# Will this change to a Trainium2 kernel pass its check?

The kernel runs 3 model parts in a row (tinystar, lstm, stablelm) on the 8 cores of one Trainium2 chip. It is written with Tile and Bass and kept as a source tree under src/, which a build step joins into one file. The check builds it, runs it in the instruction-level simulator with the race detector on, and compares the outputs with a reference. The source before the change passes.

## The change

~~~diff
--- a/src/tinystar/ffn.py
+++ b/src/tinystar/ffn.py
@@ -4,7 +4,7 @@
 from src.common.warm import warm
 from src.tinystar.config import B_M, B_UP, BLOCKS, D, EPS, G_M, KT, PARTS, UT
 from src.tinystar.project import normed
-GROUPS = ((0, 0, 4), (0, 4, 5), (0, 8, 0), (1, 0, 1), (1, 4, 4), (1, 8, 5))
+UP_BANKS = (4, 5, 0, 1, 4, 5)
 def chain(s, out, lhs, weights, part, ready, stop):
     n = 6 * len(weights)
     for k in range(n):
@@ -37,31 +37,25 @@
     norm.finish_stats(s, p, EPS)
     s.pe.wait(s.dve, s.dve.n)
     awake(3)
-def up(s, arena, p, l, weights):
-    nc, groups, counts = s.lanes.nc, [], {}
-    for g, (side, first, bank) in enumerate(GROUPS):
-        if g >= 4:
-            s.pe.wait(s.act, groups[g - 4])
-        ht = (p.ht, p.htx[l])[side]
-        for i in range(4):
-            t = first + i
-            w = weights[t // 6][:, :, t % 6::6]
+def up(s, arena, p, l, weights, side, counts):
+    nc, ht = s.lanes.nc, (p.ht, p.htx[l])[side]
+    for g, bank in enumerate(UP_BANKS[3 * side:3 * side + 3]):
+        if side and g:
+            s.pe.wait(s.act, counts[0, 4 * g - 1])
+        for t in range(4 * g, 4 * g + 4):
+            i, w = t % 4, weights[t // 6][:, :, t % 6::6]
             for k in range(KT):
                 last = nc.tensor.matmul(arena.bank(bank)[:, i * P:(i + 1) * P], lhsT=w[:, k, :], rhs=ht[:, k, :], start=k == 0, stop=k == KT - 1)
         n = s.pe.mark(last)
-        if side:
-            if first:
-                p.slots.free(s, weights[first // 4 - 1])
-            else:
-                arrived = n
+        first = n if g == 0 else first
+        if side and g:
+            p.slots.free(s, weights[g - 1])
         s.act.wait(s.pe, n)
-        for i in range(4):
-            t = first + i
-            n = s.act.mark(nc.scalar.activation(p.hid[:, side, t, :], arena.bank(bank)[:, i * P:(i + 1) * P], Act.Gelu_apprx_tanh,
-                                                bias=p.vec[l][:, B_UP + t:B_UP + t + 1]))
-            counts[side, t] = n
-        groups.append(n)
-    return counts, arrived
+        for t in range(4 * g, 4 * g + 4):
+            i = t % 4
+            counts[side, t] = s.act.mark(nc.scalar.activation(p.hid[:, side, t, :], arena.bank(bank)[:, i * P:(i + 1) * P], Act.Gelu_apprx_tanh,
+                                                              bias=p.vec[l][:, B_UP + t:B_UP + t + 1]))
+    return first
 def others(s, arena, p, weights, counts):
     for h, (cols, lane) in enumerate(zip(PARTS, (s.act, s.dve))):
         out = arena.bank(6 + h)[:, 0:cols.stop - cols.start]
@@ -92,9 +86,11 @@
     with Section(lanes, f"up{l}") as s:
         if beside:
             beside(s)
-        counts, arrived = up(s, arena, p, l, ups)
+        counts = {}
+        up(s, arena, p, l, ups, 0, counts)
+        own(s, arena, c, p, l, p.hid[:, 0], downs, D, 1, lambda k: s.pe.wait(s.act, counts[0, k]), False)
+        arrived = up(s, arena, p, l, ups, 1, counts)
         s.hand(s.act, p.hid)
-        own(s, arena, c, p, l, p.hid[:, 0], downs, D, 1, lambda k: s.pe.wait(s.act, counts[0, k]), False)
         others(s, arena, p, downs, counts)
         s.done(s.pe, p.ht, p.htx[l], *downs, p.hid, p.rows[l], c.ones, *pairs)
         s.done(s.act, p.vec[l], pairs[0], pairs[2], pairs[3])
--- a/src/tinystar/project.py
+++ b/src/tinystar/project.py
@@ -1,6 +1,7 @@
 from src.common import norm
 from src.common.order import Section
 from src.common.types import P, Act, Alu
+from src.common.warm import warm
 from src.tinystar.config import B_A, B_KV, B_Q, E, G_A, HEADS, KT, PARTS, PER, ROWS, SCALE
 def normed(s, arena, c, p, l, gain, bias):
     vec = p.vec[l]
@@ -45,7 +46,6 @@
             s.give(2 + n, lane)
             s.done(lane, arena.pairs[1 + n // 2])
         counts.append(ready)
-    p.slots.free(s, w)
     s.done(s.pe, p.ht, *arena.pairs[1:])
     s.done(s.dve, p.qt, p.vec[l])
     s.done(s.act, p.qt, p.vec[l])
@@ -57,7 +57,10 @@
         s.done(s.dve, p.mv, p.xn, *p.x)
         keys_values(s, arena, p, l, tiles)
         s.done(s.pe, p.xn, c.ident)
-        counts = queries(s, arena, p, l, p.slots.take(), tiles)
+        w = p.slots.take()
+        counts = queries(s, arena, p, l, w, tiles)
+        warm(s, arena, 0, c.ident[:], w[:, 0, 0:512], 7)
+        p.slots.free(s, w)
         c.table(s, Act.Exp)
         s.sp.wait(s.pe, counts[2])
         stream.pump(s, loads)
--- a/src/tinystar/start.py
+++ b/src/tinystar/start.py
@@ -1,6 +1,7 @@
 from src.common import moves, norm
 from src.common.order import Section
 from src.common.types import F32, P, Alu
+from src.common.warm import warm
 from src.tinystar import load
 from src.tinystar.config import E, EPS, NEG, PARTS, ROWS
 def gaps(nc, gap):
@@ -34,6 +35,9 @@
         stream.pump(s, 2)
         c.load_core(s)
         rows_beyond(s, p)
+        s.pe.wait(s.dve, s.dve.n - 2)
+        warm(s, arena, 0, c.ident[E:P, :], p.qt[E:P, 0, :], 8)
+        s.done(s.pe, p.qt)
         norm.stats(s, [p.tokens[:, part] for part in PARTS], p, EPS)
         for part, x in zip(PARTS, p.x):
             moves.copy(s, s.act, x[:], p.tokens[:, part])
~~~

## Review

The change adds two warm calls, moves a free of the weight slot and splits up into two sides. Which files does src/ hold, and how large is the tree around ffn.py, project.py and start.py?

~~~text
$ wc -l src/*
    1 src/NAME
  206 src/build.py
   38 src/common/arena.py
   35 src/common/consts.py
   37 src/common/exchange.py
   15 src/common/moves.py
   28 src/common/norm.py
   76 src/common/order.py
   42 src/common/stream.py
    6 src/common/types.py
    7 src/common/warm.py
  129 src/duet.py
   62 src/lstm/cell.py
    6 src/lstm/config.py
   18 src/lstm/load.py
   35 src/lstm/plan.py
   41 src/lstm/project.py
   38 src/lstm/start.py
   25 src/lstm/steps.py
   10 src/main.py
   25 src/outputs.py
   51 src/schedule.py
  143 src/stablelm/attend.py
   11 src/stablelm/config.py
   88 src/stablelm/heads.py
   17 src/stablelm/keys.py
   42 src/stablelm/load.py
   16 src/stablelm/output.py
   55 src/stablelm/plan.py
  168 src/tinystar/attend.py
   16 src/tinystar/config.py
  118 src/tinystar/ffn.py
   17 src/tinystar/layers.py
   54 src/tinystar/load.py
   46 src/tinystar/plan.py
   65 src/tinystar/project.py
   61 src/tinystar/start.py
 1848 total
~~~

The listing answered it: 1848 lines, with warm.py 7 lines, order.py 76, start.py 61, project.py 65 and ffn.py 118. What does Section do with wait, mark, hand and done in order.py?

~~~text
$ cat -n src/common/order.py | sed -n '1,76p'
1	class Lane:
2	    def __init__(self, engine, sem):
3	        self.engine, self.sem, self.n, self.seen = engine, sem, 0, {}
4	    def mark(self, inst, by=1):
5	        inst.then_inc(self.sem, by)
6	        self.n += by
7	        return self.n
8	    def wait(self, other, n):
9	        if n > self.seen.get(other, 0):
10	            self.engine.wait_ge(other.sem, n)
11	            self.seen[other] = n
12	    def wait_self(self):
13	        self.wait(self, self.n)
14	class Lanes:
15	    def __init__(self, tc, dmas):
16	        nc = tc.nc
17	        self.tc, self.nc = tc, nc
18	        self.spare = [tc.alloc_semaphore(f"dma{i}") for i in range(dmas)]
19	        self.pe = Lane(nc.tensor, tc.alloc_semaphore("lane_pe"))
20	        self.act = Lane(nc.scalar, tc.alloc_semaphore("lane_act"))
21	        self.dve = Lane(nc.vector, tc.alloc_semaphore("lane_dve"))
22	        self.pool = Lane(nc.gpsimd, tc.alloc_semaphore("lane_pool"))
23	        self.sp = Lane(nc.sync, None)
24	        self.dmas = []
25	    def dma(self):
26	        lane = Lane(None, self.spare.pop(0))
27	        self.dmas.append(lane)
28	        return lane
29	class Section:
30	    def __init__(self, lanes, name):
31	        self.lanes, self.name, self.keys, self.credits, self.arrivals = lanes, name, {}, {}, {}
32	        self.ends, self.hands, self.banks = {}, [], {}
33	        self.pe, self.act, self.dve, self.pool, self.sp = lanes.pe, lanes.act, lanes.dve, lanes.pool, lanes.sp
34	    def _all(self):
35	        return [self.pe, self.act, self.dve, self.pool, self.sp, *self.lanes.dmas]
36	    def __enter__(self):
37	        for lane in self._all():
38	            lane.n, lane.seen = 0, {}
39	        self.guard = self.lanes.tc.tile_critical(name=self.name, done=self.keys)
40	        self.guard.__enter__()
41	        return self
42	    def done(self, lane, *tensors):
43	        self.banks.update({(lane, t.name): (lane.n, t) for t in tensors if t.name.startswith("banks")})
44	        self.ends.setdefault(lane, {}).update((t.name, t) for t in tensors if not t.name.startswith("banks"))
45	    def hand(self, lane, *tensors, skip=0):
46	        self.hands.append((lane, lane.n + skip, tensors))
47	    def alone(self, c, lane, *tensors):
48	        self.hand(lane, *tensors)
49	        lane.mark(lane.engine.copy(c.spark[:], c.minus_half[:]) if lane is self.act else lane.engine.engine_nop())
50	    def early(self, lane, *tensors):
51	        lane.engine.clobber_nop([lane.engine.lower_ap(t[:]) for t in tensors])
52	    def give(self, what, lane, n=None):
53	        self.credits.setdefault(what, []).append((lane, lane.n if n is None else n))
54	    def claim(self, lane, *what):
55	        for one in what:
56	            for other, n in self.credits.pop(one, ()):
57	                lane.wait(other, n)
58	    def arrived(self, lane, tensor):
59	        for dma, n in self.arrivals.get(tensor.name, ()):
60	            lane.wait(dma, n)
61	    def load(self, lane, out, in_, *tensors, engine=None, run=None):
62	        cap = {"max_dma_last_dim": run} if run else {}
63	        n = lane.mark((engine or self.lanes.nc.sync).dma_start(out=out, in_=in_, **cap), 16)
64	        if tensors:
65	            self.done(lane, *tensors)
66	        return n
67	    def __exit__(self, *args):
68	        if args[0] is None:
69	            for (lane, _), (n, bank) in self.banks.items():
70	                self.keys.setdefault((lane.sem, n), []).append(bank[:])
71	            for lane, n, tensors in self.hands:
72	                self.keys.setdefault((lane.sem, min(n, lane.n)), []).extend(t[:] for t in tensors)
73	            for lane in self._all():
74	                if lane.n:
75	                    self.keys.setdefault((lane.sem, lane.n), []).extend(t[:] for t in self.ends.get(lane, {}).values())
76	        return self.guard.__exit__(*args)
~~~

The listing shows start.py with 61 lines, and the change puts a warm there with a wait on the DVE count less two. What instructions surround that place, and which lane writes p.qt?

~~~text
$ cat -n src/tinystar/start.py | sed -n '1,61p'
1	from src.common import moves, norm
2	from src.common.order import Section
3	from src.common.types import F32, P, Alu
4	from src.tinystar import load
5	from src.tinystar.config import E, EPS, NEG, PARTS, ROWS
6	def gaps(nc, gap):
7	    for g in range(P // ROWS):
8	        nc.gpsimd.iota(gap[ROWS * g:ROWS * (g + 1), :], [[-128, 2], [-1, 8], [-8, 16]], base=0, channel_multiplier=8,
9	                       allow_small_or_imprecise_dtypes=True)
10	def rows_beyond(s, p):
11	    nc = s.lanes.nc
12	    s.dve.mark(nc.vector.memset(p.qt[E:P, :, :], 0.0))
13	    s.dve.mark(nc.vector.memset(p.kt[E:P, :, :], 1.0))
14	    s.dve.mark(nc.vector.memset(p.vt[:, :, E:], 1.0))
15	    s.done(s.dve, p.qt, p.kt, p.vt)
16	def masks(s, arena, c, p, gap):
17	    nc = s.lanes.nc
18	    s.dve.mark(nc.vector.tensor_scalar(gap[:], gap[:], c.core[:, 0:1], 0.0, Alu.add, Alu.is_ge))
19	    s.dve.wait_self()
20	    n = s.dve.mark(nc.vector.tensor_scalar(p.mask[:], gap[:], 1.0, -NEG, Alu.subtract, Alu.mult))
21	    s.pe.wait(s.dve, n)
22	    ps = arena.bank16(6)[:, 0:2 * P]
23	    n = moves.turn(s, c, ps, [p.mask[:, j * P:(j + 1) * P] for j in range(2)])
24	    moves.copy_after(s, s.act, p.maskt[:].rearrange("p j n -> p (j n)"), ps, (s.pe, n))
25	    s.done(s.dve, gap, p.mask, c.core)
26	    s.done(s.act, p.maskt, arena.pairs[3])
27	    s.done(s.pe, arena.pairs[3])
28	def run(lanes, arena, c, p, stream, ins, vectors):
29	    nc = lanes.nc
30	    gap = arena.region("act", skip=36 * 1024).take("gap", [P, 2 * P], F32)
31	    gaps(nc, gap)
32	    with Section(lanes, "start") as s:
33	        load.first_vectors(s, ins, p, 0, vectors, nc.scalar)
34	        stream.pump(s, 2)
35	        c.load_core(s)
36	        rows_beyond(s, p)
37	        norm.stats(s, [p.tokens[:, part] for part in PARTS], p, EPS)
38	        for part, x in zip(PARTS, p.x):
39	            moves.copy(s, s.act, x[:], p.tokens[:, part])
40	        s.done(s.act, p.tokens, *p.x)
41	        s.done(s.dve, p.tokens)
42	        load.first_columns(s, arena, c, p, 0, 4, vectors)
43	        s.done(s.pe, arena.pairs[2], c.ident)
44	        s.done(s.dve, arena.pairs[2])
45	    return gap
46	def later(lanes, arena, c, p, ins, gap, vectors):
47	    with Section(lanes, "masks") as s:
48	        masks(s, arena, c, p, gap)
49	        load.other_vectors(s, ins, p, 0, vectors)
50	        load.first_vectors(s, ins, p, 1, vectors)
51	        load.other_vectors(s, ins, p, 1, vectors)
52	        s.done(s.pe, p.mask, c.ident)
53	def second_vectors(lanes, arena, c, p):
54	    with Section(lanes, "vectors") as s:
55	        load.other_columns(s, p, 0)
56	        load.other_columns(s, p, 1)
57	        load.first_columns(s, arena, c, p, 1, 5, Arrived())
58	        s.done(s.pe, arena.pairs[2], c.ident)
59	        s.done(s.dve, arena.pairs[2])
60	class Arrived:
61	    n = 0
~~~

The listing shows warm.py with 7 lines, which both new calls use. Which bank does warm write, with what operands, and does it mark or wait on anything?

~~~text
$ cat -n src/common/warm.py | sed -n '1,7p'
1	def warm(s, arena, bank, lhs, rhs, n):
2	    s.claim(s.pe, bank)
3	    for _ in range(n):
4	        last = s.lanes.nc.tensor.matmul(arena.bank(bank), lhsT=lhs, rhs=rhs, start=True, stop=True)
5	    if n:
6	        s.pe.mark(last)
7	        s.done(s.pe, arena.pairs[bank // 2])
~~~

The listing shows ffn.py with 118 lines, the file changed most. How do up, own and others order the engines and banks?

~~~text
$ cat -n src/tinystar/ffn.py | sed -n '1,80p'
1	from src.common import moves, norm
2	from src.common.order import Section
3	from src.common.types import P, Act, Alu
4	from src.common.warm import warm
5	from src.tinystar.config import B_M, B_UP, BLOCKS, D, EPS, G_M, KT, PARTS, UT
6	from src.tinystar.project import normed
7	GROUPS = ((0, 0, 4), (0, 4, 5), (0, 8, 0), (1, 0, 1), (1, 4, 4), (1, 8, 5))
8	def chain(s, out, lhs, weights, part, ready, stop):
9	    n = 6 * len(weights)
10	    for k in range(n):
11	        ready(k)
12	        s.arrived(s.pe, weights[k // 6])
13	        last = s.lanes.nc.tensor.matmul(out, lhsT=lhs[:, k, :], rhs=weights[k // 6][:, k % 6, part], start=k == 0, stop=stop and k == n - 1)
14	    return last
15	def own(s, arena, c, p, l, lhs, weights, row, h, ready=lambda k: None, stop=True):
16	    part = PARTS[h]
17	    out, bias = arena.bank(2 + h)[:, 0:part.stop - part.start], p.rows[l][:, row + part.start:row + part.stop]
18	    chain(s, out, lhs, weights, part, ready, False)
19	    return s.pe.mark(s.lanes.nc.tensor.matmul(out, lhsT=c.ones[:, 0:P], rhs=bias, start=False, stop=stop))
20	def residual(s, arena, p, ends, y=None):
21	    nc, counts = s.lanes.nc, []
22	    for h, (part, n) in enumerate(zip(PARTS, ends)):
23	        s.dve.wait(s.pe, n)
24	        out = arena.bank(2 + h)[:, 0:part.stop - part.start]
25	        counts.append(s.dve.mark(nc.vector.tensor_tensor(p.x[h][:] if y is None else y[:, part], p.x[h][:], out, Alu.add)))
26	        if y is None:
27	            s.dve.wait_self()
28	            s.dve.mark(nc.vector.bn_stats(p.st[:, h, :], p.x[h][:]))
29	    s.done(s.dve, arena.pairs[1])
30	    s.hand(s.dve, *p.x)
31	    return counts
32	def statistics(s, arena, c, p, rhs):
33	    awake = lambda n: warm(s, arena, 0, c.ident[:], rhs, n)
34	    awake(6)
35	    s.pe.wait(s.dve, s.dve.n)
36	    awake(4)
37	    norm.finish_stats(s, p, EPS)
38	    s.pe.wait(s.dve, s.dve.n)
39	    awake(3)
40	def up(s, arena, p, l, weights):
41	    nc, groups, counts = s.lanes.nc, [], {}
42	    for g, (side, first, bank) in enumerate(GROUPS):
43	        if g >= 4:
44	            s.pe.wait(s.act, groups[g - 4])
45	        ht = (p.ht, p.htx[l])[side]
46	        for i in range(4):
47	            t = first + i
48	            w = weights[t // 6][:, :, t % 6::6]
49	            for k in range(KT):
50	                last = nc.tensor.matmul(arena.bank(bank)[:, i * P:(i + 1) * P], lhsT=w[:, k, :], rhs=ht[:, k, :], start=k == 0, stop=k == KT - 1)
51	        n = s.pe.mark(last)
52	        if side:
53	            if first:
54	                p.slots.free(s, weights[first // 4 - 1])
55	            else:
56	                arrived = n
57	        s.act.wait(s.pe, n)
58	        for i in range(4):
59	            t = first + i
60	            n = s.act.mark(nc.scalar.activation(p.hid[:, side, t, :], arena.bank(bank)[:, i * P:(i + 1) * P], Act.Gelu_apprx_tanh,
61	                                                bias=p.vec[l][:, B_UP + t:B_UP + t + 1]))
62	            counts[side, t] = n
63	        groups.append(n)
64	    return counts, arrived
65	def others(s, arena, p, weights, counts):
66	    for h, (cols, lane) in enumerate(zip(PARTS, (s.act, s.dve))):
67	        out = arena.bank(6 + h)[:, 0:cols.stop - cols.start]
68	        n = s.pe.mark(chain(s, out, p.hid[:, 1], weights, cols, lambda k: s.pe.wait(s.act, counts[1, k]), True))
69	        moves.copy_after(s, lane, p.part[:, cols], out, (s.pe, n))
70	        s.hand(lane, p.part)
71	def run(lanes, arena, c, p, l, stream, exchange, loads, y=None, tail=None, beside=None):
72	    pairs = arena.pairs
73	    with Section(lanes, f"out{l}") as s:
74	        c.table(s, Act.Gelu_apprx_tanh)
75	        w_o = p.slots.take()
76	        residual(s, arena, p, [own(s, arena, c, p, l, p.mix, [w_o], 0, h) for h in range(2)])
77	        statistics(s, arena, c, p, w_o[:, 0, 0:512])
78	        p.slots.free(s, w_o)
79	        stream.pump(s, loads[0])
80	        s.done(s.pe, p.mix, p.rows[l], c.ones, pairs[1], c.ident)
~~~

The listing shows project.py with 65 lines, where the free of w moves behind a new warm. What do queries and keys_values do with the banks and the slot w?

~~~text
$ cat -n src/tinystar/project.py | sed -n '1,65p'
1	from src.common import norm
2	from src.common.order import Section
3	from src.common.types import P, Act, Alu
4	from src.tinystar.config import B_A, B_KV, B_Q, E, G_A, HEADS, KT, PARTS, PER, ROWS, SCALE
5	def normed(s, arena, c, p, l, gain, bias):
6	    vec = p.vec[l]
7	    ready = max(norm.centre(s, p.xn[:, part], x[:], p) for part, x in zip(PARTS, p.x))
8	    tiles = []
9	    for h, (lane, ks) in enumerate(((s.dve, range(4)), (s.act, range(4, KT)))):
10	        ps = arena.bank16(6 + h)
11	        n = norm.turn(s, c, 6 + h, ps, [p.xn[:, k::KT] for k in ks], ready)
12	        lane.wait(s.pe, n)
13	        for i, k in enumerate(ks):
14	            out = norm.scale(s, lane, p.ht[:, k, :], ps[:, i * P:(i + 1) * P], vec[:, gain + k:gain + k + 1], vec[:, bias + k:bias + k + 1])
15	            tiles.append((lane, out))
16	    return tiles
17	def chain(s, out, weights, p, tiles):
18	    for k in range(KT):
19	        s.pe.wait(*tiles[k])
20	        last = s.lanes.nc.tensor.matmul(out, lhsT=weights(k), rhs=p.ht[:, k, :], start=k == 0, stop=k == KT - 1)
21	    return s.pe.mark(last)
22	def keys_values(s, arena, p, l, tiles):
23	    out = arena.bank(0)[:, 0:P]
24	    n = chain(s, out, lambda k: p.wkv[l][:, k, :], p, tiles)
25	    s.dve.wait(s.pe, n)
26	    s.dve.mark(s.lanes.nc.vector.tensor_scalar(p.kv[:], out, p.vec[l][:, B_KV:B_KV + 1], None, Alu.add))
27	    s.hand(s.dve, p.kv)
28	    s.done(s.dve, arena.pairs[0])
29	    s.done(s.pe, p.wkv[l], arena.pairs[0])
30	def queries(s, arena, p, l, w, tiles):
31	    nc, counts = s.lanes.nc, []
32	    for n in range(HEADS // 2):
33	        out = arena.bank(2 + n)[:, 0:P]
34	        s.claim(s.pe, 2 + n)
35	        ready = chain(s, out, lambda k: w[:, k, n * P:(n + 1) * P], p, tiles)
36	        for half, lane in enumerate((s.act, s.dve)):
37	            h, rows = 2 * n + half, slice(half * E, (half + 1) * E)
38	            dst = p.qt[0:E, h // PER, :].rearrange("p (m h i) -> p m h i", h=PER, i=ROWS)[:, :, h % PER, :]
39	            src, bias = out[rows].rearrange("p (m i) -> p m i", i=ROWS), p.vec[l][rows, B_Q + h:B_Q + h + 1]
40	            lane.wait(s.pe, ready)
41	            if half:
42	                lane.mark(nc.vector.tensor_scalar(dst, src, SCALE, bias, Alu.mult, Alu.add))
43	            else:
44	                lane.mark(nc.scalar.activation(dst, src, Act.Identity, bias=bias, scale=SCALE))
45	            s.give(2 + n, lane)
46	            s.done(lane, arena.pairs[1 + n // 2])
47	        counts.append(ready)
48	    p.slots.free(s, w)
49	    s.done(s.pe, p.ht, *arena.pairs[1:])
50	    s.done(s.dve, p.qt, p.vec[l])
51	    s.done(s.act, p.qt, p.vec[l])
52	    return counts
53	def run(lanes, arena, c, p, l, stream, loads):
54	    norm.power(lanes, c, p)
55	    with Section(lanes, f"project{l}") as s:
56	        tiles = normed(s, arena, c, p, l, G_A, B_A)
57	        s.done(s.dve, p.mv, p.xn, *p.x)
58	        keys_values(s, arena, p, l, tiles)
59	        s.done(s.pe, p.xn, c.ident)
60	        counts = queries(s, arena, p, l, p.slots.take(), tiles)
61	        c.table(s, Act.Exp)
62	        s.sp.wait(s.pe, counts[2])
63	        stream.pump(s, loads)
64	        s.done(s.dve, p.ht, p.rstd)
65	        s.done(s.act, p.ht)
~~~

The hazards are that warm in project writes bank 0, which the DVE reads for p.kv at project.py line 26, that own reads downs before side 1 frees ups, the start count and the bank reuse. project.py lines 22 to 29 show no give for bank 0 after the DVE read at line 26. Does turn, scale, centre or finish_stats in norm.py claim or give a bank that makes the PE wait for a later DVE count?

~~~text
$ cat -n src/common/norm.py | sed -n '1,28p'
1	from contextlib import nullcontext
2	from src.common import moves
3	from src.common.types import Act, Alu
4	def stats(s, chunks, p, eps):
5	    for i, x in enumerate(chunks):
6	        s.dve.mark(s.lanes.nc.vector.bn_stats(p.st[:, i, :], x))
7	    finish_stats(s, p, eps)
8	def finish_stats(s, p, eps):
9	    nc = s.lanes.nc
10	    s.dve.wait_self()
11	    s.dve.mark(nc.vector.bn_aggr(p.mv[:], p.st[:]))
12	    s.dve.wait_self()
13	    s.dve.mark(nc.vector.tensor_scalar(p.rstd[:], p.mv[:, 1:2], eps, None, Alu.add))
14	    s.hand(s.dve, p.rstd, p.st, p.mv)
15	def power(lanes, c, p, send=None):
16	    with lanes.tc.issue_after(send.ins) if send is not None else nullcontext():
17	        lanes.nc.gpsimd.tensor_tensor(p.rstd[:], p.rstd[:], c.minus_half[:], Alu.pow)
18	def centre(s, out, x, p):
19	    return s.dve.mark(s.lanes.nc.vector.tensor_scalar(out, x, p.mv[:, 0:1], p.rstd[:, 0:1], Alu.subtract, Alu.mult))
20	def turn(s, c, bank, ps, tiles, ready):
21	    s.claim(s.pe, bank)
22	    s.pe.wait(s.dve, ready)
23	    return moves.turn(s, c, ps, tiles)
24	def scale(s, lane, out, ps, gain, bias):
25	    nc = s.lanes.nc
26	    if lane is s.dve:
27	        return lane.mark(nc.vector.tensor_scalar(out, ps, gain, bias, Alu.mult, Alu.add))
28	    return lane.mark(nc.scalar.activation(out, ps, Act.Identity, bias=bias, scale=gain))
~~~

norm.py answered it: turn claims, but centre and scale give nothing, so no printed line makes the PE wait for the p.kv count at project.py line 26. ffn.py line 12 makes the PE wait for the arrivals of a weight, and ffn.py line 54 frees ups. How does stream.py issue loads, and what does the take or free of a slot wait for?

~~~text
$ cat -n src/common/stream.py | sed -n '1,42p'
1	RING = 10
2	class Load:
3	    def __init__(self, tensor, *copies, run=None):
4	        self.tensor, self.copies, self.names, self.run = tensor, copies, [tensor.name], run
5	    def over(self, *tensors):
6	        self.names += [t.name for t in tensors]
7	        return self
8	class Slots:
9	    def __init__(self, tensors):
10	        self.tensors, self.put, self.got = tensors, 0, 0
11	    def free(self, s, *tensors):
12	        s.hand(s.pe, *tensors)
13	        for t in tensors:
14	            s.give(t.name, s.pe)
15	    def load(self, view):
16	        self.put += 1
17	        t = self.tensors[(self.put - 1) % len(self.tensors)]
18	        return Load(t, (t[:], view), run=1536)
19	    def halves(self, low, high):
20	        load = self.load(low)
21	        half = load.tensor.shape[0] // 2
22	        return Load(load.tensor, (load.tensor[0:half], low), (load.tensor[half:], high), run=1536)
23	    def take(self):
24	        self.got += 1
25	        return self.tensors[(self.got - 1) % len(self.tensors)]
26	class Stream:
27	    def __init__(self, lanes):
28	        self.lanes = lanes
29	        self.rings = [lanes.dma() for i in range(RING)]
30	        self.loads, self.sent = [], 0
31	    def add(self, loads):
32	        self.loads += loads
33	    def pump(self, s, n=1):
34	        for load in self.loads[self.sent:self.sent + n]:
35	            lane = self.rings[self.sent % RING]
36	            s.sp.wait(lane, lane.n)
37	            s.claim(s.sp, *load.names)
38	            for out, in_ in load.copies:
39	                s.load(lane, out, in_, run=load.run)
40	            s.hand(lane, load.tensor)
41	            s.arrivals.setdefault(load.tensor.name, []).append((lane, lane.n))
42	            self.sent += 1
~~~

stream.pump takes loads in counts. Which loads does schedule.py add to the stream, in what order, and what does it pass as beside?

~~~text
$ cat -n src/schedule.py | sed -n '1,51p'
1	from src.common.arena import Arena
2	from src.common.consts import Consts
3	from src.common.exchange import Exchange
4	from src.common.order import Lanes
5	from src.common.stream import RING, Stream
6	from src.duet import Duet
7	from src.outputs import Outputs
8	from src.lstm import load as lstm_load
9	from src.lstm import start as lstm_start
10	from src.lstm.config import STEPS
11	from src.lstm.plan import Plan as LstmPlan
12	from src.stablelm import load as stablelm_load
13	from src.stablelm.keys import Keys
14	from src.stablelm.plan import Plan as StablelmPlan
15	from src.tinystar import layers as tinystar
16	from src.tinystar import load as tinystar_load
17	from src.tinystar.plan import Plan as TinystarPlan
18	SENDS = 2 + 2 * 2 + 2 + STEPS + 1 + 1 + STEPS // 2 + 2 + 2
19	DMAS = RING + 4
20	def all_loads(ins, c, ts, ls, sl):
21	    first, second = tinystar_load.loads(ins, ts, 0), tinystar_load.loads(ins, ts, 1)
22	    keys = stablelm_load.cache(sl.raw, ins["stablelm_k_past"])
23	    values = stablelm_load.cache(sl.values, ins["stablelm_v_past"])
24	    w_q, w_k, w_v, w_o = stablelm_load.weights(ins, sl)
25	    slots = ts.slots.tensors
26	    for i, load in enumerate(values[12:]):
27	        load.over(sl.keys[i])
28	    for i, slot in ((0, 5), (2, 2), (4, 3), (6, 4)):
29	        for load in values[i:i + 2]:
30	            load.over(slots[slot])
31	    w_back, w_in, h0a, h0b, c0, *rest = lstm_load.loads(ins, c, ls)
32	    start = [c0.over(slots[6]), h0a.over(slots[0]), h0b.over(slots[1]), *rest]
33	    heads = [*(half.over(slots[0]) for half in w_q), *(half.over(slots[1]) for half in w_k)]
34	    w_v = [half.over(slots[6]) for half in w_v]
35	    return [*first, *second[:3], *keys[:9], *second[3:], *values[:2], w_back, w_in, *keys[9:], *start, *heads[:2], *w_v, *heads[2:], *values[2:12], *w_o, *values[12:]]
36	def run(tc, ins, outs):
37	    nc = tc.nc
38	    arena, lanes = Arena(nc), Lanes(tc, DMAS)
39	    ts, ls, sl = TinystarPlan(arena), LstmPlan(arena), StablelmPlan(arena)
40	    stream = Stream(lanes)
41	    def first(s, c):
42	        tinystar_load.first(s, ins, c, ts, lanes.dma())
43	    c = Consts(lanes, arena, first)
44	    outputs = Outputs(nc, outs, c.pid)
45	    stream.add(all_loads(ins, c, ts, ls, sl))
46	    keys, vectors = Keys(sl), lanes.dma()
47	    buffers = [*(t[:] for t in (*ts.kvall, *ts.htx, ts.partx, *ls.xt, *ls.state, sl.x, *sl.mixall, *sl.y2all)), *outputs.buffers()]
48	    with Exchange(tc, SENDS, buffers) as exchange:
49	        hand_over = lambda s, ready: lstm_start.turned(s, arena, c, ls, ready)
50	        tinystar.run(lanes, arena, c, ts, stream, exchange, ins, vectors, ls.y0, hand_over, lambda s: keys.turn(s, 14))
51	        Duet(lanes, arena, c, ls, sl, keys, stream, exchange, ins, vectors).run(outputs)
~~~

layers.py has 17 lines and likely passes loads and beside to ffn.py. Which load counts reach pump, and do both layers run project and ffn?

~~~text
$ cat -n src/tinystar/layers.py | sed -n '1,17p'
1	from src.tinystar import attend, ffn, project, start
2	from src.tinystar.config import E, LAYERS
3	def run(lanes, arena, c, p, stream, exchange, ins, vectors, y, tail, beside):
4	    gap = start.run(lanes, arena, c, p, stream, ins, vectors)
5	    for l in range(LAYERS):
6	        project.run(lanes, arena, c, p, l, stream, (1, 0)[l])
7	        exchange.gather(p.kvall[l][:], p.kv[:])
8	        if l == 0:
9	            start.later(lanes, arena, c, p, ins, gap, vectors)
10	        attend.run(lanes, arena, c, p, l, stream, (7, 10)[l])
11	        if l == 0:
12	            start.second_vectors(lanes, arena, c, p)
13	            lanes.nc.gpsimd.memset(p.qt[E:E + 1, :, :], 0.0)
14	        if l == 0:
15	            ffn.run(lanes, arena, c, p, l, stream, exchange, (5, 4, 2))
16	        else:
17	            ffn.run(lanes, arena, c, p, l, stream, exchange, (3, 10, 0), y, tail, beside)
~~~

start.py lines 33 and 42 call load.first_vectors and first_columns, and the slots are filled from somewhere. Which lanes, banks and loads does tinystar/load.py use, in what slot order?

~~~text
$ cat -n src/tinystar/load.py | sed -n '1,54p'
1	import concourse.bass as bass
2	from src.common.stream import Load
3	from src.common.types import P, Alu
4	from src.tinystar.config import B_A, B_KV, B_M, B_Q, B_UP, BLOCKS, D, E, G_A, G_M, HEADS, KT, SCALE
5	def first(s, ins, c, p, lane):
6	    view = ins["tinystar_x"].rearrange("(i c) d -> i c d", c=8)[:, bass.ds(c.pid, 1), :]
7	    return s.load(lane, p.tokens[:], view.rearrange("i c d -> i (c d)"), p.tokens)
8	def key_value_weights(ins, p, l):
9	    view = lambda name: ins[name][l, :, :].rearrange("(p k) n -> p k n", k=KT)
10	    return Load(p.wkv[l], (p.wkv[l][:, :, 0:E], view("tinystar_w_k")), (p.wkv[l][:, :, E:P], view("tinystar_w_v")))
11	def first_vectors(s, ins, p, l, lane, engine=None):
12	    load = lambda out, in_: s.load(lane, out, in_, engine=engine)
13	    for at, name in ((G_A, "g_a"), (B_A, "b_a")):
14	        load(p.vec16[l][:, at:at + KT], ins["tinystar_" + name][l, :].rearrange("(p k) -> p k", k=KT))
15	    heads = ins["tinystar_b_q"][l, :].rearrange("(h e) -> h e", e=E)
16	    for h, name in enumerate(("b_k", "b_v")):
17	        cols = slice(h * E, (h + 1) * E)
18	        load(p.vrows[l][0:HEADS, cols], heads)
19	        load(p.vrows[l][HEADS:HEADS + 1, cols], ins["tinystar_" + name][l:l + 1, :])
20	    s.done(lane, p.vrows[l], p.vec16[l])
21	def other_vectors(s, ins, p, l, lane):
22	    load = lambda out, in_: s.load(lane, out, in_)
23	    for at, name in ((G_M, "g_m"), (B_M, "b_m")):
24	        load(p.other16[l][:, at - G_M:at - G_M + KT], ins["tinystar_" + name][l, :].rearrange("(p k) -> p k", k=KT))
25	    up = ins["tinystar_b_up"][l, :].rearrange("(b p k) -> p b k", p=P, k=KT)
26	    load(p.other16[l][:, B_UP - G_M:].rearrange("p (b k) -> p b k", k=KT), up)
27	    for h, name in enumerate(("b_o", "b_down")):
28	        load(p.rows[l][0:1, h * D:(h + 1) * D], ins["tinystar_" + name][l:l + 1, :])
29	    s.done(lane, p.rows[l], p.other16[l])
30	def first_columns(s, arena, c, p, l, bank, lane):
31	    nc = s.lanes.nc
32	    n = HEADS + 1
33	    ps = arena.bank16(bank)[:, 0:n]
34	    s.pe.wait(lane, lane.n)
35	    k = s.pe.mark(nc.tensor.transpose(ps, p.vrows[l][:], c.ident[0:n, 0:n]))
36	    s.done(s.pe, p.vrows[l])
37	    s.dve.wait(lane, lane.n)
38	    s.dve.mark(nc.vector.tensor_copy(p.vec[l][:, 0:G_M], p.vec16[l][:]))
39	    s.dve.wait(s.pe, k)
40	    s.dve.mark(nc.vector.tensor_scalar(p.vec[l][:, B_Q:B_KV], ps[:, 0:HEADS], SCALE, None, Alu.mult))
41	    s.dve.mark(nc.vector.tensor_copy(p.vec[l][:, B_KV:B_KV + 1], ps[:, HEADS:n]))
42	    s.done(s.dve, p.vec[l], p.vec16[l])
43	def other_columns(s, p, l):
44	    s.dve.mark(s.lanes.nc.vector.tensor_copy(p.vec[l][:, G_M:B_Q], p.other16[l][:]))
45	    s.done(s.dve, p.vec[l], p.other16[l])
46	def blocks(ins, p, l):
47	    view = lambda name: ins[name][l, :, :].rearrange("(p k) n -> p k n", k=KT)
48	    up = view("tinystar_w_up")
49	    down = ins["tinystar_w_down"][l, :, :].rearrange("(b p k) n -> b p k n", p=P, k=KT)
50	    w_o = ins["tinystar_w_o"][l, :, :].rearrange("(u k e) n -> u e k n", u=2, e=E)
51	    loads = [p.slots.load(view("tinystar_w_q")), p.slots.halves(w_o[0], w_o[1])]
52	    return loads + [p.slots.load(up[:, :, b * D:(b + 1) * D]) for b in range(BLOCKS)] + [p.slots.load(down[b]) for b in range(BLOCKS)]
53	def loads(ins, p, l):
54	    return [key_value_weights(ins, p, l), *blocks(ins, p, l)]
~~~

Downs are pumped in attend, ahead of up. The p.kv read of bank 0 is marked by the DVE after the tile counts the PE waits for, and queries waits for the same tile counts again. Does the check report bank 0 between project.py line 26 and the new warm?

## Verdict

1. The change adds a warm on bank 0 in start and in project, and in ffn.py runs own between the two sides of up.
2. start: dve.n - 2 after rows_beyond (start.py lines 12 to 14, three marks) is the count of the p.qt memset. Closed.
3. up: bank 4 is rewritten after counts[0, 3], bank 5 after counts[0, 7], the last gelu of each group. Slots are freed after the same groups. Both layers' downs are loaded by attend's pump, so own need not wait for a slot that side 1 frees. Closed.
4. project: the slot is now freed after the warm that reads it. Closed.
5. project, bank 0: keys_values has the DVE read columns 0 to P for p.kv (line 26) and gives no credit. Before, nothing later in that section wrote bank 0. Now warm's claim of 0 (warm.py line 2) finds no credit. queries waits for tile counts (line 19), marked in normed before the p.kv read, and its claims of banks 2 + n (line 34) find no credit either.
6. The weightiest risk is step 5: the PE write and DVE read of bank 0 are unordered, even if the query matmuls lie between them. It comes out as a data race.

Forecast: data race.

## The check

~~~text
tile_stack_tinystar_lstm_stablelm.py: 35 modules, 1681 lines
E   concourse.bass_interp.WorkerRaceCondition: Worker process crashed during simulation: 1 (exit code 1), 2 (exit code 1), 3 (exit code 1), 4 (exit code 1), 5 (exit code 1), 6 (exit code 1), 7 (exit code 1), 8 (exit code 1)
E   Worker 1 raised bass_rust.PsumBankConflict: PSUM bank conflict (core 0): PE WRITE(banks01) and the earlier DVE READ(banks01) both use PSUM bank 0, partitions 0-31, and nothing orders them: the earlier instruction is DVE instruction #20 and engine PE is only synchronized with DVE instructions through #19. Two engines may not access one 2048-byte PSUM bank within the same 32-partition quadrant at the same time, reads included and whether or not their bytes overlap (here partitions 0-127 on DVE and 0-127 on PE): the bank is one single-ported RAM per partition and the hardware does not arbitrate. On trn2 the NEFF runs to completion and NRT reports TRAINIUM_NC_ERROR_TYPE_PSUM_COLLISION (NRT_EXEC_COMPLETED_WITH_ERR, code 1004), a colliding read can return corrupted data and a colliding Activation or DVE write is mostly dropped; measured for every pairing of a PE write, an Activation read or write and a DVE read or write in one block, clean across quadrants and across banks. Order the two with a semaphore wait, or put them on different banks. (neuron-cc's scheduler fences such pairs, in
E   Prior Instruction I-387 : DVE TensorScalarPtr wait:S[lane_pe]>=5 out=[dt.bfloat16@timed_kernel/ts_kv_104_set:[[128, 128], [1, 128]]] in=[dt.float32@banks01_set:[[1024, 128], [1, 128]], dt.float32@timed_kernel/ts_vec0_134_set+48:[[49, 128], [1, 1]]] op0=AluOpType.add reverse0=False op1=AluOpType.bypass reverse1=False apply_transpose=False is_tensor_scalar_addr=False is_scalar_tensor_tensor=False is_tensor_tensor_scan=False negate_second_output=False  update:S[lane_dve]++1 layer=timed_kernel
E   Current Instruction I-448 :  PE Matmult out=[dt.float32@banks01_set:[[1024, 128], [1, 512]]] in=[dt.bfloat16@timed_kernel/ts_w0_136_set:[[4608, 128], [1, 512]], dt.bfloat16@timed_kernel/ident_265_set:[[128, 128], [1, 128]]] start_tensor_calc=True stop_tensor_calc=True tile_size=(128, 128) tile_position=(0, 0)  layer=timed_kernel
E   Prior READ AP: PhysicalAccessPattern(ap=[[1024, 128], [1, 128]], offset=0, dtype=dt.float32, dynamic_ap_info=None, memref='banks01', memsetref='banks01_set', shape_register=None, bass_ap=None)
E   Current WRITE AP: PhysicalAccessPattern(ap=[[1024, 128], [1, 512]], offset=0, dtype=dt.float32, dynamic_ap_info=None, memref='banks01', memsetref='banks01_set', shape_register=None, bass_ap=None)
E   Prior Instruction Traceback:
E     File "test_sim_stack_tinystar_lstm_stablelm.py", line 1161, in test_tile_stack_tinystar_lstm_stablelm
E       _rtest()
E     File "test_sim_stack_tinystar_lstm_stablelm.py", line 867, in test_tile_stack_tinystar_lstm_stablelm
E       _ret = tile_stack_tinystar_lstm_stablelm_kernel(tc, ins, outs)
E     File "src/main.py:10, in tile_stack_tinystar_lstm_stablelm_kernel
E       schedule__run(tc, ins, outs)
E     File "src/schedule.py:50, in schedule__run
E       tinystar_layers__run(lanes, arena, c, ts, stream, exchange, ins, vectors, ls.y0, hand_over, lambda s: keys.turn(s, 14))
E     File "src/tinystar/layers.py:6, in tinystar_layers__run
E       tinystar_project__run(lanes, arena, c, p, l, stream, (1, 0)[l])
E     File "src/tinystar/project.py:58, in tinystar_project__run
E       tinystar_project__keys_values(s, arena, p, l, tiles)
E     File "src/tinystar/project.py:27, in tinystar_project__keys_values
E       s.dve.mark(s.lanes.nc.vector.tensor_scalar(p.kv[:], out, p.vec[l][:, tinystar_config__B_KV:tinystar_config__B_KV + 1], None, common_types__Alu.add))
E   Current Instruction Traceback:
E     File "test_sim_stack_tinystar_lstm_stablelm.py", line 1161, in test_tile_stack_tinystar_lstm_stablelm
E       _rtest()
E     File "test_sim_stack_tinystar_lstm_stablelm.py", line 867, in test_tile_stack_tinystar_lstm_stablelm
E       _ret = tile_stack_tinystar_lstm_stablelm_kernel(tc, ins, outs)
E     File "src/main.py:10, in tile_stack_tinystar_lstm_stablelm_kernel
E       schedule__run(tc, ins, outs)
E     File "src/schedule.py:50, in schedule__run
E       tinystar_layers__run(lanes, arena, c, ts, stream, exchange, ins, vectors, ls.y0, hand_over, lambda s: keys.turn(s, 14))
E     File "src/tinystar/layers.py:6, in tinystar_layers__run
E       tinystar_project__run(lanes, arena, c, p, l, stream, (1, 0)[l])
E     File "src/tinystar/project.py:62, in tinystar_project__run
E       common_warm__warm(s, arena, 0, c.ident[:], w[:, 0, 0:512], 7)
E     File "src/common/warm.py:4, in common_warm__warm
E       last = s.lanes.nc.tensor.matmul(arena.bank(bank), lhsT=lhs, rhs=rhs, start=True, stop=True)
E   (The other workers' errors are in this exception's `raised`, and on stderr.)
1 failed
~~~

## Finding the cause

The check answered yes: PE WRITE and DVE READ of bank 0, with DVE instruction #20 unordered and PE knowing DVE through #19. Which lines does the changed project.py now have for keys_values, the query chain and the warm, so that a credit for bank 0 can be given?

~~~text
$ cat -n src/tinystar/project.py | sed -n '18,68p'
18	def chain(s, out, weights, p, tiles):
19	    for k in range(KT):
20	        s.pe.wait(*tiles[k])
21	        last = s.lanes.nc.tensor.matmul(out, lhsT=weights(k), rhs=p.ht[:, k, :], start=k == 0, stop=k == KT - 1)
22	    return s.pe.mark(last)
23	def keys_values(s, arena, p, l, tiles):
24	    out = arena.bank(0)[:, 0:P]
25	    n = chain(s, out, lambda k: p.wkv[l][:, k, :], p, tiles)
26	    s.dve.wait(s.pe, n)
27	    s.dve.mark(s.lanes.nc.vector.tensor_scalar(p.kv[:], out, p.vec[l][:, B_KV:B_KV + 1], None, Alu.add))
28	    s.hand(s.dve, p.kv)
29	    s.done(s.dve, arena.pairs[0])
30	    s.done(s.pe, p.wkv[l], arena.pairs[0])
31	def queries(s, arena, p, l, w, tiles):
32	    nc, counts = s.lanes.nc, []
33	    for n in range(HEADS // 2):
34	        out = arena.bank(2 + n)[:, 0:P]
35	        s.claim(s.pe, 2 + n)
36	        ready = chain(s, out, lambda k: w[:, k, n * P:(n + 1) * P], p, tiles)
37	        for half, lane in enumerate((s.act, s.dve)):
38	            h, rows = 2 * n + half, slice(half * E, (half + 1) * E)
39	            dst = p.qt[0:E, h // PER, :].rearrange("p (m h i) -> p m h i", h=PER, i=ROWS)[:, :, h % PER, :]
40	            src, bias = out[rows].rearrange("p (m i) -> p m i", i=ROWS), p.vec[l][rows, B_Q + h:B_Q + h + 1]
41	            lane.wait(s.pe, ready)
42	            if half:
43	                lane.mark(nc.vector.tensor_scalar(dst, src, SCALE, bias, Alu.mult, Alu.add))
44	            else:
45	                lane.mark(nc.scalar.activation(dst, src, Act.Identity, bias=bias, scale=SCALE))
46	            s.give(2 + n, lane)
47	            s.done(lane, arena.pairs[1 + n // 2])
48	        counts.append(ready)
49	    s.done(s.pe, p.ht, *arena.pairs[1:])
50	    s.done(s.dve, p.qt, p.vec[l])
51	    s.done(s.act, p.qt, p.vec[l])
52	    return counts
53	def run(lanes, arena, c, p, l, stream, loads):
54	    norm.power(lanes, c, p)
55	    with Section(lanes, f"project{l}") as s:
56	        tiles = normed(s, arena, c, p, l, G_A, B_A)
57	        s.done(s.dve, p.mv, p.xn, *p.x)
58	        keys_values(s, arena, p, l, tiles)
59	        s.done(s.pe, p.xn, c.ident)
60	        w = p.slots.take()
61	        counts = queries(s, arena, p, l, w, tiles)
62	        warm(s, arena, 0, c.ident[:], w[:, 0, 0:512], 7)
63	        p.slots.free(s, w)
64	        c.table(s, Act.Exp)
65	        s.sp.wait(s.pe, counts[2])
66	        stream.pump(s, loads)
67	        s.done(s.dve, p.ht, p.rstd)
68	        s.done(s.act, p.ht)
~~~

Those lines show that keys_values, lines 23 to 30, gives no credit after the DVE read at line 27, while the warm at line 62 claims bank 0 through warm.py line 2. Does the check pass once the DVE gives bank 0 right after that read?

The message names a PSUM bank conflict on bank 0: the PE write of warm (warm.py line 4, called at project.py line 62) against the DVE read that makes p.kv (project.py line 27); the PE knows the DVE through #19 and the read is #20. The PE waits for the DVE tile counts of normed, which precede that read, and queries adds no later DVE wait. keys_values gives no credit for bank 0, so warm's claim at warm.py line 2 finds nothing to wait for. The change set this off by adding the warm on bank 0 at line 62; the earlier source had no PE write to bank 0 after keys_values in that section, so the missing credit did no harm.

~~~diff
--- a/src/tinystar/project.py
+++ b/src/tinystar/project.py
@@ -25,6 +25,7 @@
     n = chain(s, out, lambda k: p.wkv[l][:, k, :], p, tiles)
     s.dve.wait(s.pe, n)
     s.dve.mark(s.lanes.nc.vector.tensor_scalar(p.kv[:], out, p.vec[l][:, B_KV:B_KV + 1], None, Alu.add))
+    s.give(0, s.dve)
     s.hand(s.dve, p.kv)
     s.done(s.dve, arena.pairs[0])
     s.done(s.pe, p.wkv[l], arena.pairs[0])
~~~

The check likely passes. The claim in warm makes the PE wait for the DVE count of the p.kv read, which itself waits for keys_values, so no cycle arises. The other parts of the change, in start and in up, were found ordered and likely show no further fault.

~~~text
tile_stack_tinystar_lstm_stablelm.py: 35 modules, 1682 lines
Relative error of output 0 in the simulator: 4.581e-03
Relative error of output 1 in the simulator: 4.905e-03
Relative error of output 2 in the simulator: 5.984e-03
1 passed
~~~

## Why

In the project section, keys_values in src/tinystar/project.py has the DVE read bank 0 to make p.kv. The change added a warm that writes bank 0 from the PE after the queries. warm claims bank 0, but keys_values gave no credit for it, so the claim added no wait. The DVE tile counts that the PE awaits in chain come before the p.kv read. The check reported a PsumBankConflict under WorkerRaceCondition: the read is DVE instruction #20, and the PE was synchronized only through #19. Adding s.give(0, s.dve) right after the read, with the rest of the change kept, made the check pass, which isolates the missing order.

To carry away: in this section the check failed when the PE wrote bank 0 again with no credit from the DVE read to claim, and passed when that credit was given, while the source before the change had no such later write.

Read before the verdict: src/common/order.py:1-76, src/tinystar/start.py:1-61, src/common/warm.py:1-7, src/tinystar/ffn.py:1-80, src/tinystar/project.py:1-65, src/common/norm.py:1-28, src/common/stream.py:1-42, src/schedule.py:1-51, src/tinystar/layers.py:1-17, src/tinystar/load.py:1-54.
